# Will this change to a Trainium2 kernel pass its check?

The kernel runs 3 model parts in a row (dino, conformer, roberta) on the 8 cores of one Trainium2 chip. It is written with Tile and Bass and kept as a source tree under src/, which a build step joins into one file. The check builds it, runs it in the instruction-level simulator with the race detector on, and compares the outputs with a reference. The source before the change passes.

## The change

~~~diff
--- a/src/common/rows.py
+++ b/src/common/rows.py
@@ -1,4 +1,4 @@
-from src.common.base import BF16, ENG
+from src.common.base import BF16, ENG, P
 from src.common.order import Disjoint
 from src.common.routes import arms_of
 class RowsOut:
@@ -11,7 +11,7 @@
     def arrived(self, sem="rows", part=None):
         self.m.exchange.wait(sem, [self.image if part is None else part])
     def store(self, view=None):
-        view = view or (lambda t: t[:, :])
+        view = view or (lambda t: t[:, :].rearrange("(a b) n -> b a n", b=P))
         for _ in arms_of(self.m.tc, 0, ENG.SP):
             self.stores.add(self.m.nc.sync.dma_start(out=view(self.out), in_=view(self.image)))
 class DieTiles:
--- a/src/roberta/layers.py
+++ b/src/roberta/layers.py
@@ -8,7 +8,7 @@
     A, ACT, add, B, down, down_both, exp_table, f_add, f_read, f_residual, f_root, f_scale, f_turn, POOL, read,
     residual, root, scale, send_down, Steps, turn, w,
 )
-def _ffn(k, steps, layer):
+def _ffn(k, steps, layer, store_last_layer):
     ffn, scratch = steps.ffn, k.consts.scratch
     if layer == 0:
         for row in ((0, 0), (1, 0), (0, 1), (1, 1), (0, 2), (1, 2)):
@@ -26,6 +26,8 @@
     steps(down_both(A, 3), send_down(A, 0), send_down(A, 1), residual(B))
     ffn.up(1, range(2, 4))
     steps(w(6 if layer else 8))
+    if layer:
+        store_last_layer()
     ffn.up_pipeline(1, range(4, 9))
     steps(f_add(A, 0), f_add(A, 1), f_root(A, on=POOL), f_scale(A, 0), f_scale(A, 1), f_residual(A, on=POOL))
     ffn.up(1, range(9, 10))
@@ -87,9 +89,9 @@
             steps(*FIRST)
         else:
             k.banks.order()
-            steps(*attention(18, 18, lambda s: store_last_layer()) if layer == 1 else attention(12, 16))
+            steps(*attention(18, 18) if layer == 1 else attention(12, 16))
         if layer < NL - 1:
-            _ffn(k, steps, layer)
+            _ffn(k, steps, layer, store_last_layer)
         else:
             _ffn_last(k, steps)
 def store(k):
--- a/src/roberta/orders.py
+++ b/src/roberta/orders.py
@@ -24,9 +24,9 @@
     gelu(A, 1), gelu(A, 7), up2(A, 3), gelu(A, 12), gelu(A, 8), gelu(A, 9), gelu(A, 2), gelu(A, 3), gelu(A, 13),
     gelu(A, 10), gelu(A, 14), gelu(A, 15), gelu(A, 11),
 )
-def attention(after_A, after_B, *beside):
+def attention(after_A, after_B):
     return (
-        send_down(B, 1), V(A, 0), Q(A, 2), Q(A, 0), K(A, 2), w(after_B), *beside, V(A, 1), K(A, 0), V(A, 2), Q(A, 1),
+        send_down(B, 1), V(A, 0), Q(A, 2), Q(A, 0), K(A, 2), w(after_B), V(A, 1), K(A, 0), V(A, 2), Q(A, 1),
         K(A, 1), Q(A, 3), Q_out(A, 0, on=ACT), f_add(B, 0), f_add(B, 1), f_root(B, on=POOL), f_scale(B, 0),
         f_turn(B, 0), f_scale(B, 1), V(A, 3), f_turn(B, 1), f_read(B, 4, on=ACT), K(A, 3), f_turn(B, 2),
         f_residual(B, on=POOL), f_read(B, 5, on=ACT), K_out(A, 1, on=ACT), f_read(B, 0), f_read(B, 1), V(B, 0),
~~~

## Review

The change moves store_last_layer into the layer 1 feed-forward and edits the lines after 80 of src/roberta/layers.py, where attention is scheduled. The question for these lines is how store_last_layer reaches the layer loop and what follows it.

~~~text
$ cat -n src/roberta/layers.py | sed -n '80,140p'
80	def layers(k, store_last_layer):
81	    start(k)
82	    steps = None
83	    for layer in range(NL):
84	        k.arena.enter(f"layer_{layer}")
85	        steps = Steps(k, layer, steps)
86	        if layer == 0:
87	            steps(*FIRST)
88	        else:
89	            k.banks.order()
90	            steps(*attention(18, 18, lambda s: store_last_layer()) if layer == 1 else attention(12, 16))
91	        if layer < NL - 1:
92	            _ffn(k, steps, layer)
93	        else:
94	            _ffn_last(k, steps)
95	def store(k):
96	    for X, ch in GATHERS:
97	        cols = slice(0, D) if X == 0 else col(ch)
98	        view = lambda t: t[:, :].rearrange("(t h p) d -> h p t d", t=4, h=2)[X, :, :, cols]
99	        k.rows_out.arrived(f"rows{X}{ch}", view(k.rows_out.image))
100	        k.rows_out.store(view)
~~~

The change rewrites the default view in RowsOut.store in src/common/rows.py. The question for these lines is what shape the image and out have.

~~~text
$ cat -n src/common/rows.py | sed -n '1,80p'
1	from src.common.base import BF16, ENG
2	from src.common.order import Disjoint
3	from src.common.routes import arms_of
4	class RowsOut:
5	    def __init__(self, m, name, out):
6	        self.m, self.out = m, out
7	        self.image = m.nc.dram_tensor(f"{name}_rows", list(out.shape), BF16)
8	        self.stores = Disjoint(m.tc, "disjoint parts of the output")
9	    def send(self, block_of, src_of, sem="rows", **how):
10	        self.m.exchange.send(lambda r: [(0, self.image[block_of(r)], src_of(r), sem)], "rows_sent", **how)
11	    def arrived(self, sem="rows", part=None):
12	        self.m.exchange.wait(sem, [self.image if part is None else part])
13	    def store(self, view=None):
14	        view = view or (lambda t: t[:, :])
15	        for _ in arms_of(self.m.tc, 0, ENG.SP):
16	            self.stores.add(self.m.nc.sync.dma_start(out=view(self.out), in_=view(self.image)))
17	class DieTiles:
18	    def __init__(self, m, tiles, times):
19	        self.m, self.tiles, self.times, self.sent = m, tiles, times, 0
20	        self.sems = [f"x{j}" for j in range(1, len(tiles))]
21	    def send(self, cols, sent):
22	        self.sent += 1
23	        plan = lambda r: [(r ^ j, t[:, cols], self.tiles[0][:, cols], f"x{j}") for j, t in enumerate(self.tiles) if j]
24	        self.m.exchange.send(plan, sent)
25	        if self.sent == self.times:
26	            for j, sem in enumerate(self.sems, 1):
27	                self.m.exchange.wait(sem, [self.tiles[j]])
~~~

src/roberta/layers.py calls store_last_layer as a parameter and store with its own view; rows.py shows image as a DRAM tensor. The question is where store_last_layer, rows_out, RowsOut and arrived are defined and called across src.

~~~text
$ grep -rnE 'store_last_layer|rows_out|RowsOut|\.arrived\(|layers\(|\.store\(' src
src/dino/down.py:52:            self.store(c)
src/dino/down.py:65:        k.rows_out.send(lambda r: (own(r), slice(0, width)), lambda r: k.onward.tiles[0][:])
src/dino/down.py:67:    k.rows_out.send(lambda r: (own(r), slice(width, KT * P)), lambda r: k.rest_rows[:])
src/dino/down.py:68:    k.rows_out.send(lambda r: (slice(extra_row(r), extra_row(r) + TE), slice(0, KT * P)), lambda r: k.extra_rows[:])
src/dino/down.py:85:    k.rows_out.arrived()
src/dino/side_jobs.py:42:    sec.side.run(lambda: k.vectors.turn(k.pe, bank), lambda: k.vectors.store(k.nc, bank))
src/dino/project.py:33:    Projection(k, what, c, peer).store()
src/dino/plan.py:88:    shared = [k.h2all, k.parts_got, k.rows_out.image, *k.onward.tiles[1:]]
src/dino/ln1.py:112:    q_first.store()
src/dino/ln1.py:173:    v[0].store()
src/dino/ln1.py:178:    v[1].store()
src/dino/ln1.py:186:        v[t].store()
src/schedule.py:5:from src.common.rows import DieTiles, RowsOut
src/schedule.py:35:            layer.rows_out = RowsOut(m, layer.name, layer.out)
src/schedule.py:63:            mlp_1(c, d.rows_out.store)
src/schedule.py:72:            layers(r, c.rows_out.store)
src/common/rows.py:4:class RowsOut:
src/roberta/layers.py:67:    k.rows_out.send(block, mine, sem=f"rows{X}{ch}", sources=[k.fin[X][:, cols]])
src/roberta/layers.py:80:def layers(k, store_last_layer):
src/roberta/layers.py:90:            steps(*attention(18, 18, lambda s: store_last_layer()) if layer == 1 else attention(12, 16))
src/roberta/layers.py:99:        k.rows_out.arrived(f"rows{X}{ch}", view(k.rows_out.image))
src/roberta/layers.py:100:        k.rows_out.store(view)
src/roberta/start.py:25:            c.store(k.nc, ps)
src/roberta/plan.py:43:    k.exchange.open(BLOCK, [*k.recv, k.rows_out.image])
src/roberta/steps.py:36:own_out = step(lambda s, name, on: s.k.hand_over.own.store(s.att, name, on == ACT))
src/roberta/steps.py:37:peer_out = step(lambda s, name, on: s.k.hand_over.peer.store(s.att, name, on == ACT))
src/conformer/params.py:21:    c.blocks[i].store(c.nc, bank)
src/conformer/mlp_1.py:53:def mlp_1(c, store_last_layer):
src/conformer/mlp_1.py:55:    store_last_layer()
src/conformer/mlp_2.py:42:    rows = area.tile([P, D], BF16, name="rows_out")
src/conformer/mlp_2.py:57:    c.rows_out.send(lambda rank: (slice(P * rank, P * (rank + 1)), slice(0, D)), lambda rank: rows[:])
src/conformer/mlp_2.py:58:    c.rows_out.arrived()
src/conformer/plan.py:57:    shared = [*c.halo_recv, c.rows_out.image, *c.h2[1:], *c.part2.values(), *c.onward.shared()]
~~~

The grep showed schedule.py handing d.rows_out.store to mlp_1 and c.rows_out.store to layers. The question is the phase order.

~~~text
$ cat -n src/schedule.py | sed -n '1,80p'
1	import contextlib
2	from src.common.arena import Span
3	from src.common.base import ENG
4	from src.common.machine import Machine
5	from src.common.rows import DieTiles, RowsOut
6	from src.conformer import plan as conformer_plan
7	from src.conformer.attend import attention as conformer_attention
8	from src.conformer.config import Conformer
9	from src.conformer.conv import convolution
10	from src.conformer.mlp_1 import mlp_1, own_slot
11	from src.conformer.mlp_1 import prepare as prepare_conformer
12	from src.conformer.mlp_2 import mlp_2
13	from src.dino import plan as dino_plan
14	from src.dino.attention import attention as dino_attention
15	from src.dino.config import ONWARD_CHUNKS, Dino
16	from src.dino.down import close_rows, down
17	from src.dino.gate_up import gate_up
18	from src.dino.ln1 import ln1
19	from src.dino.oproj import oproj_and_ln2
20	from src.roberta import plan as roberta_plan
21	from src.roberta.config import Roberta
22	from src.roberta.hand_over import HandOver
23	from src.roberta.layers import layers, store
24	from src.roberta.start import prepare as prepare_roberta
25	STAGES = (*dino_plan.STAGES, *conformer_plan.STAGES, *roberta_plan.STAGES)
26	CONSTANTS = {"common.const": Span(0, 2048, STAGES[0], STAGES[-1])}
27	AREAS = {**CONSTANTS, **dino_plan.AREAS, **conformer_plan.AREAS, **roberta_plan.AREAS}
28	BANKS = {**dino_plan.BANKS, **conformer_plan.BANKS}
29	FIRST_BURST = 16
30	def run(tc, ins, outs):
31	    with contextlib.ExitStack() as stack:
32	        m = Machine(tc, stack, AREAS, BANKS, STAGES)
33	        d, c, r = (kind(m, ins[kind.name], out) for kind, out in zip((Dino, Conformer, Roberta), outs))
34	        for layer in (d, c, r):
35	            layer.rows_out = RowsOut(m, layer.name, layer.out)
36	        m.stream.add([*dino_plan.weights(d), *conformer_plan.weights(c), *roberta_plan.weights(r)])
37	        all_stages(m, d, c, r)
38	def all_stages(m, d, c, r):
39	    tc, enter = m.tc, m.arena.enter
40	    enter("ln1")
41	    ln1(d)
42	    enter("attention")
43	    dino_attention(d)
44	    tc.no_sync_barrier()
45	    with tc.manual_schedule(engines={ENG.PE, ENG.SP, ENG.Pool}):
46	        with tc.manual_schedule(engines={ENG.Activation, ENG.DVE}):
47	            enter("oproj")
48	            d.onward = DieTiles(m, conformer_plan.input_tiles(c), ONWARD_CHUNKS)
49	            oproj_and_ln2(d)
50	            enter("gate_up")
51	            gate_up(d, lambda: first_of_conformer(m, c))
52	        tc.no_sync_barrier()
53	        with tc.manual_schedule():
54	            enter("down")
55	            c.load("w_f1down", "w_k", depth=2)
56	            rest = down(d)
57	            enter("hand_over")
58	            own = own_slot(c, lambda: d.rows_stored)
59	            for _ in rest:
60	                next(own)
61	            enter("mlp_1")
62	            close_rows(d)
63	            mlp_1(c, d.rows_out.store)
64	            enter("attend")
65	            conformer_attention(c)
66	            enter("conv")
67	            c.onward = HandOver(r)
68	            convolution(c)
69	            enter("mlp_2")
70	            mlp_2(c, lambda: first_of_roberta(m, r))
71	            enter("layer_0")
72	            layers(r, c.rows_out.store)
73	            store(r)
74	            m.exchange.close()
75	def first_of_conformer(m, c):
76	    prepare_conformer(c)
77	    m.stream.depth = 3
78	    c.load("w_f1up")
79	def first_of_roberta(m, r):
80	    prepare_roberta(r)
~~~

The grep named src/conformer/mlp_1.py as the caller of the dino store and mlp_2.py as the caller of arrived for the conformer. The question is where the conformer rows arrive.

~~~text
$ cat -n src/conformer/mlp_2.py | sed -n '1,59p'
1	from src.common.base import ACTF, ALU, BANK, BF16, F32, P
2	from src.common.evacuate import copy
3	from src.common.norm import rstd_by_sqrt, scale_first, scale_last
4	from src.conformer.attend import keep_warm
5	from src.conformer.config import D, EPS, OUT_GROUPS
6	from src.conformer.mlp import Mlp, flat
7	from src.conformer.residual import turn_of
8	def mlp_2(c, prefetch):
9	    nc = c.nc
10	    mlp = Mlp(c, "f2", c.area("mlp_2"), c.h2)
11	    dst, use = mlp.up_begin(0)
12	    turn_of(c, c.x, c.norm, ("g_f2", "b_f2"), c.h2[0]).run_shared(use)
13	    nc.vector.scalar_tensor_tensor(c.pre[:], c.bias_sum[:], 0.5, c.x[:], op0=ALU.mult, op1=ALU.add)
14	    mlp.share("sent")
15	    c.table(ACTF.Silu)
16	    out_rows(c)
17	    for on_act in (False, True):
18	        c.m.read_sides(on_act)
19	    c.stream.hold(mlp.silu(0, dst))
20	    c.load("w_f2down")
21	    prefetch()
22	    mlp.up_slots_alone((1, 2, 3))
23	    parts = mlp.down_others(c.part2, "sent")
24	    for j in (2, 3):
25	        nc.vector.scalar_tensor_tensor(c.pre[:], flat(c.part2[j]), 0.5, c.pre[:], op0=ALU.mult, op1=ALU.add)
26	    c.table(ACTF.Sqrt)
27	    st = mlp.down_own(c.part2[1], c.pre, c.x)
28	    final_rows(c, st)
29	    c.exchange.sent("sent", [*c.edges, *parts, mlp.h[0]])
30	def out_rows(c):
31	    c.out_rows = {}
32	    for name, tag in (("g_out", "x_hi"), ("b_out", "x_lo")):
33	        to = c.out_rows[name] = c.area("free").tile([P, D], BF16, name=f"{name}_row", tag=tag)
34	        for lo in range(0, D, BANK):
35	            bank = c.psum1(f"{name}{lo}")
36	            c.free.spread(c.pe, name, bank[:], lo)
37	            copy(c.nc, False, to[:, lo : lo + BANK], bank[:])
38	def final_rows(c, st):
39	    nc, area = c.nc, c.area("mlp_2")
40	    keep_warm(c, 3)
41	    gain, bias = c.out_rows["g_out"], c.out_rows["b_out"]
42	    rows = area.tile([P, D], BF16, name="rows_out")
43	    mean, var = st.moments()
44	    t = {}
45	    def first(i):
46	        cols = slice(*OUT_GROUPS[i])
47	        t[i] = area.tile([P, cols.stop - cols.start], F32, name="fin", bufs=2)
48	        scale_first(nc, t[i][:], c.x[:, cols], mean, gain[:, cols])
49	    rstd = rstd_by_sqrt(nc, c.area("small"), var, c.consts.eps[EPS], between=lambda: first(0))
50	    for i, group in enumerate(OUT_GROUPS):
51	        cols = slice(*group)
52	        if i:
53	            first(i)
54	        scale_last(nc, rows[:, cols], t[i][:], rstd, bias[:, cols])
55	        c.onward.group(i, rows[:, cols])
56	    c.onward.send_rows(rows)
57	    c.rows_out.send(lambda rank: (slice(P * rank, P * (rank + 1)), slice(0, D)), lambda rank: rows[:])
58	    c.rows_out.arrived()
59	    c.exchange.sent("rows_sent", [rows, c.onward.own.turned])
~~~

The dino row count is still open, and the new view needs a multiple of P. The question is the values of the constants in src/dino/config.py.

~~~text
$ cat -n src/dino/config.py | sed -n '1,60p'
1	from src.common.base import CORES, P, TOKENS
2	from src.common.machine import Layer
3	T = 1152
4	NT = T // P
5	D = 1536
6	KT = D // P
7	H = 3
8	E = 64
9	HD = H * E
10	VW = E + 2
11	F = 4096
12	TH = T // 2
13	TL = T // CORES
14	G = 2
15	TG = TL // G
16	TE = TL - P
17	FH = F // 2
18	FT = FH // P
19	FC = 512
20	NFC = FH // FC
21	FPC = FC // P
22	DR = 4
23	NDR = FT // DR
24	SPLIT = 8
25	EPS = 1e-6
26	SCALE = 0.125
27	COL_Q01, COL_QK2, COL_K01, COL_V = 0, P, 2 * P, 3 * P
28	BIAS_Q01, BIAS_K01, BIAS_QK2, BIAS_V01, BIAS_V2 = range(5)
29	CHUNKS = ((0, P), (P, P), (2 * P, P), (3 * P, P), (4 * P, E))
30	NC = len(CHUNKS)
31	V_FIRST = 3
32	OUT_CHUNKS = ((0, 4), (4, 2), (6, 2), (8, 4))
33	ONWARD_CHUNKS = 3
34	PART_TILES = 2
35	class Dino(Layer):
36	    name = "dino"
37	def chunk_at(c, peer):
38	    first, n = CHUNKS[c]
39	    if peer:
40	        first = TH if c == NC - 1 else TH + E + first
41	    return slice(first, first + n)
42	def chunk_row(c, side):
43	    return (NC - 1) * 2 * P + E * side if c == NC - 1 else P * (2 * c + side)
44	def extra_row(rank):
45	    return chunk_row(NC - 1, rank % 2) + TE * (rank // 2)
46	def input_shard_spec() -> dict[str, tuple]:
47	    by_head = (None, TOKENS)
48	    return {
49	        "w_q": by_head,
50	        "w_k": by_head,
51	        "w_v": by_head,
52	        "b_q": (TOKENS,),
53	        "b_k": (TOKENS,),
54	        "b_v": (TOKENS,),
55	        "w_gate": (None, "hbm"),
56	        "w_up": (None, "hbm"),
57	        "b_gate": ("hbm",),
58	        "b_up": ("hbm",),
59	        "w_down": ("hbm", None),
60	    }
~~~

src/dino/config.py gives T = 1152 rows and the new view splits them by P. In layers.py the store now runs for any nonzero layer before NL - 1, so the question is the value of NL.

~~~text
$ cat -n src/roberta/config.py | sed -n '1,49p'
1	from src.common.base import BF16, F32, P
2	from src.common.evacuate import copy
3	from src.common.machine import Layer
4	NL = 3
5	T = 256
6	D = 1024
7	H = 8
8	DH = 64
9	DL = H * DH
10	F = 2048
11	KD, KO, KF = D // P, DL // P, F // P
12	VP = 66
13	EPS = 1e-5
14	SCALE = 0.125
15	class Roberta(Layer):
16	    name = "roberta"
17	    def __init__(self, m, ins, out):
18	        super().__init__(m, ins, out)
19	        self.u, self.res, self.fin = {}, {}, {}
20	        self.banks = self.arena.free_banks(4)
21	    def bank(self, shape, dtype=F32, n=1):
22	        return self.banks.take(shape, dtype, n)
23	    def warm(self, n):
24	        ps = self.bank([P, 512])
25	        self.pe.warm(n, ps[:])
26	        self.banks.release(ps)
27	    def evacuate(self, out, ps, on_act, view=None):
28	        copy(self.nc, on_act, out, view(ps) if view else ps[:])
29	        self.banks.release(ps)
30	    def ring_tile(self, name):
31	        return self.area("rings").tile([P, D], BF16, name=name, bufs=2)
32	def half(X):
33	    return slice(P * X, P * (X + 1))
34	COLS = [(0, 512), (512, 1024), (512, 768), (768, 1024), (0, 640), (640, 1024)]
35	def col(ch):
36	    return slice(*COLS[ch])
37	def input_shard_spec() -> dict[str, tuple]:
38	    return {
39	        "w_q": (None, None, "hbm"),
40	        "w_k": (None, None, "hbm"),
41	        "w_v": (None, None, "hbm"),
42	        "b_q": (None, "hbm"),
43	        "b_k": (None, "hbm"),
44	        "b_v": (None, "hbm"),
45	        "w_o": (None, "hbm", None),
46	        "w_up": (None, None, "hbm"),
47	        "b_up": (None, "hbm"),
48	        "w_down": (None, "hbm", None),
49	    }
~~~

roberta/config.py gives NL = 3, so the new call runs for layer 1 and not again, which closes a double store. The question is the value of P in src/common/base.py.

~~~text
$ cat -n src/common/base.py | sed -n '1,23p'
1	import concourse.bass as bass
2	from concourse import mybir
3	BF16 = mybir.dt.bfloat16
4	F32 = mybir.dt.float32
5	INT32 = mybir.dt.int32
6	BYTES = {BF16: 2, F32: 4, INT32: 4}
7	ACTF = mybir.ActivationFunctionType
8	ALU = mybir.AluOpType
9	AXIS_X = mybir.AxisListType.X
10	ENG = mybir.EngineType
11	P = 128
12	BANK = 512
13	CORES = 8
14	DIE = 4
15	ARMS = 128
16	TOKENS = ("core_a", "core_b", "hbm")
17	INSIDE_DIE = TOKENS[1:]
18	def ap_of(tile):
19	    return tile if isinstance(tile, bass.AP) else tile[:]
20	def spread_inner(ap, n):
21	    return ap.unsqueeze(2).to_broadcast([*ap.shape, n])
22	def spread_outer(ap, n):
23	    return ap.unsqueeze(1).to_broadcast([ap.shape[0], n, ap.shape[1]])
~~~

The change moves the store from after w(18) to after w(6), so its place on the SP queue shifts. The question is what Steps and w do.

~~~text
$ cat -n src/roberta/steps.py | sed -n '1,71p'
1	from src.common.base import ACTF
2	from src.roberta.attention import Attention
3	from src.roberta.ffn import Ffn
4	from src.roberta.norm import Norm
5	from src.roberta.start import bias_columns as make_bias_columns
6	from src.roberta.start import first_residual as make_first_residual
7	from src.roberta.start import norm_columns as make_norm_columns
8	A, B = 0, 1
9	ACT, POOL = "ACT", "GpSimd"
10	def step(emit):
11	    return lambda *at, on=None: lambda s: emit(s, *at, on)
12	def both_norms(emit):
13	    return [step(lambda s, X, *at, site=site: emit(s.norm_of(site, X), *at)) for site in range(2)]
14	V = step(lambda s, X, i, on: s.att.v_mm(X, (2 * i, 2 * i + 1)))
15	K = step(lambda s, X, c, on: s.att.qk_mm("w_k", X, (c,)))
16	Q = step(lambda s, X, c, on: s.att.qk_mm("w_q", X, (c,)))
17	S = step(lambda s, X, g, on: s.att.scores(X, g))
18	turn_top = step(lambda s, X, g, on: s.att.max_T(X, g))
19	ST = step(lambda s, X, g, on: s.att.probs_mm(X, g))
20	PV = step(lambda s, X, g, on: s.att.values(X, g))
21	turn_mix = step(lambda s, X, g, on: s.att.mix_T(X, g))
22	R = step(lambda s, X, ch, on: s.att.o_residual(X, ch))
23	O = step(lambda s, X, ch, g, on: s.att.o_mm(X, ch, g))
24	up1 = step(lambda s, X, on: s.ffn.up_first(X))
25	up2 = step(lambda s, X, b, on: s.ffn.up_second(X, b))
26	down = step(lambda s, X, ch, i, on: s.ffn.down_mm(X, ch, range(4 * i, 4 * i + 4)))
27	down_both = step(lambda s, X, i, on: s.ffn.down_both(X, range(4 * i, 4 * i + 4)))
28	own = step(lambda s, name, i, on: s.k.hand_over.own.piece(name, i))
29	peer = step(lambda s, name, i, on: s.k.hand_over.peer.piece(name, i))
30	exps = step(lambda s, X, g, on: s.att.probs_exp(X, g))
31	gelu = step(lambda s, X, c, on: s.ffn.gelu_four(X, *divmod(c, 4)))
32	top = step(lambda s, X, g, on: s.att.row_max(X, g))
33	mix = step(lambda s, X, g, on: s.att.divide(X, g))
34	first_residual = step(lambda s, X, on: make_first_residual(s.k, X))
35	send_down = step(lambda s, X, ch, on: s.ffn_side().ffn.down_send(X, ch))
36	own_out = step(lambda s, name, on: s.k.hand_over.own.store(s.att, name, on == ACT))
37	peer_out = step(lambda s, name, on: s.k.hand_over.peer.store(s.att, name, on == ACT))
38	V_out = step(lambda s, X, on: s.att.v_evac(X, on == ACT))
39	K_out = step(lambda s, X, g, on: s.att.qk_evac("w_k", X, g, on == ACT))
40	Q_out = step(lambda s, X, g, on: s.att.qk_evac("w_q", X, g, on == ACT))
41	copy_top = step(lambda s, X, g, on: s.att.max_T_evac(X, g, on == ACT))
42	copy_mix = step(lambda s, X, g, on: s.att.mix_T_evac(X, g, on == ACT))
43	send_O = step(lambda s, X, ch, on: s.att.o_send(X, ch, on == ACT))
44	add, f_add = both_norms(lambda norm, ch, on: norm.add(ch))
45	root, f_root = both_norms(lambda norm, on: norm.aggregate(on == POOL))
46	scale, f_scale = both_norms(lambda norm, ch, on: norm.normalize(ch))
47	turn, f_turn = both_norms(lambda norm, part, on: norm.transpose(part))
48	read, f_read = both_norms(lambda norm, kk, on: norm.evacuate(kk, on == ACT))
49	residual, f_residual = both_norms(lambda norm, on: norm.residual(on == POOL))
50	w = lambda n: lambda s: s.k.stream.burst(n, s.k.pe.last)
51	warm = lambda n: lambda s: s.k.warm(n)
52	exp_table = lambda s: s.k.table(ACTF.Exp)
53	gelu_table = lambda s: s.k.table(ACTF.Gelu_apprx_tanh)
54	bias_columns = lambda s: make_bias_columns(s.k)
55	norm_columns = lambda s: make_norm_columns(s.k)
56	class Steps:
57	    def __init__(self, k, layer, prev):
58	        self.k, self.layer, self.prev = k, layer, prev
59	        self.att, self.ffn = Attention(k, layer), Ffn(k, layer)
60	        self.norms = {}
61	    def norm(self, site, X):
62	        if (site, X) not in self.norms:
63	            self.norms[site, X] = Norm(self.k, site, self.layer, X)
64	        return self.norms[site, X]
65	    def norm_of(self, site, X):
66	        return (self.ffn_side() if site else self).norm(site, X)
67	    def ffn_side(self):
68	        return self if self.ffn.started or self.prev is None else self.prev
69	    def __call__(self, *order):
70	        for emit in order:
71	            emit(self)
~~~

The store shares the SP engine with whatever the weight stream puts there. The question is what src/common/stream.py issues, on which engine, and what its queue waits for.

~~~text
$ cat -n src/common/stream.py | sed -n '1,68p'
1	from collections import deque
2	from src.common.arena import size_of
3	from src.common.base import BF16, P
4	from src.common.order import follow
5	RING = 8
6	WHY = "leave the DMA queues free"
7	class Weight:
8	    def __init__(self, name, room, shape, sources):
9	        self.name, (self.area, self.byte), self.shape, self.sources = name, room, shape, sources
10	        self.tiles = []
11	    def next_piece(self):
12	        i = len(self.tiles)
13	        t = self.area.place(self.shape, BF16, f"{self.name}_{i}", self.byte + i * size_of(self.shape, BF16))
14	        self.tiles.append(t)
15	        parts = self.sources[i] if isinstance(self.sources[i], list) else [(lambda t: t[:], self.sources[i])]
16	        return t, [(part(t), src() if callable(src) else src) for part, src in parts]
17	    def at(self, j):
18	        piece, i = divmod(j, self.shape[1])
19	        if piece >= len(self.tiles):
20	            raise ValueError(f"piece {piece} of {self.name} is used before it is issued")
21	        return self.tiles[piece][:, i, :]
22	    def whole(self):
23	        assert len(self.sources) == 1
24	        return self.tiles[0]
25	class Stream:
26	    def __init__(self, tc):
27	        self.tc, self.nc = tc, tc.nc
28	        self.sems = [tc.alloc_semaphore(f"stream{i}") for i in range(RING)]
29	        self.last = [i - RING for i in range(RING)]
30	        self.todo, self.sent, self.weights = deque(), [], {}
31	        self.depth, self.held = RING, None
32	    def add(self, weights):
33	        for w in weights:
34	            assert w.name not in self.weights, f"two weights {w.name}"
35	            self.weights[w.name] = w
36	            self.todo.extend([w] * len(w.sources))
37	    def hold(self, inst):
38	        self.held = inst
39	    def burst(self, pieces, behind=None):
40	        return [self._next(self.depth, behind) for _ in range(pieces)]
41	    def run(self, *names, pieces=None, behind=None, depth=None):
42	        loads = []
43	        for name in names:
44	            w = self.weights[name]
45	            for _ in range(pieces or len(w.sources) - len(w.tiles)):
46	                assert self.todo[0] is w, f"{name} is not next in the stream: {self.todo[0].name} is"
47	                d = self.depth if depth is None else depth(len(loads)) if callable(depth) else depth
48	                loads.append(self._next(d, behind))
49	        return loads
50	    def _next(self, depth, behind):
51	        w = self.todo.popleft()
52	        tile, copies = w.next_piece()
53	        sem = self._semaphore(depth)
54	        with self.tc.tile_critical(name=f"load_{w.name}", done={(sem, 16 * len(copies)): [tile]}) as section:
55	            for dst, src in copies:
56	                self.nc.sync.dma_start(out=dst, in_=src).then_inc(sem, 16)
57	        for earlier in {id(i): i for i in (behind, self.held) if i is not None}.values():
58	            follow(self.tc, section, earlier, WHY)
59	        self.sent.append(section)
60	        return section
61	    def _semaphore(self, depth):
62	        n = len(self.sent)
63	        i = self.last.index(n - depth) if n - depth in self.last else self.last.index(min(self.last))
64	        self.last[i] = n
65	        return self.sems[i]
66	def row_pieces(source, per, view="(k p) n -> p k n"):
67	    rows = source.rearrange(view, p=P)
68	    return [rows[:, k : k + per, :] for k in range(0, rows.shape[1], per)]
~~~

The new place of the store is just before ffn.up_pipeline(1, range(4, 9)). The question for src/roberta/ffn.py is whether that code or ffn.up holds an open section, switch or SP instruction around that place.

~~~text
$ cat -n src/roberta/ffn.py | sed -n '1,77p'
1	from src.common.base import ACTF, ALU, BF16, ENG, P
2	from src.common.evacuate import affine, relay
3	from src.common.sums import ColumnSums, side_by_side
4	from src.roberta.config import COLS, KD, KF, NL, T, col, half
5	from src.roberta.norm import send_sums
6	from src.roberta.plan import down, up, up_tiles
7	class Ffn:
8	    def __init__(self, k, layer):
9	        self.k, self.layer = k, layer
10	        self.ps, self.down = {}, {}
11	        self.started = False
12	    def _begin(self):
13	        if not self.started:
14	            self.started = True
15	            self.hT = self.k.area("hidden").tile([P, KF, T], BF16, name="hT")
16	    def up_first(self, X):
17	        k = self.k
18	        self._begin()
19	        for b in range(KF // 4):
20	            self.ps["up", X, b] = k.bank([P, 4, P])
21	        outs = [self.ps["up", X, b][:, i, :] for b in range(KF // 4) for i in range(4)]
22	        weight = lambda kk, c: up(k, self.layer, kk, c)
23	        for kk in range(4):
24	            side_by_side(k.pe, outs, 4, kk, kk == 0, False, weight, k.y_T[:, kk, half(X)])
25	    def up_second(self, X, b):
26	        for i in range(4):
27	            self._sum(X, 4 * b + i, self.ps["up", X, b][:, i, :], range(4, KD), skip_group_check=True)
28	    def _sum(self, X, c, out, kks=range(KD), **how):
29	        k = self.k
30	        tokens = lambda kk: k.y_T[:, kk, half(X)]
31	        return k.pe.sum(out, lambda kk: up(k, self.layer, kk, c), tokens, kks, kks[0] == 0, kks[-1] == KD - 1, **how)
32	    def gelu_four(self, X, b, i):
33	        k, ps = self.k, self.ps["up", X, b]
34	        self._gelu(X, 4 * b + i, ps[:, i, :])
35	        if i == 3:
36	            k.banks.release(ps)
37	    def _gelu(self, X, c, src):
38	        bias = self.k.params.up.col("b_up", KF * self.layer + c)
39	        return affine(self.k.nc, True, self.hT[:, c, half(X)], src, shift=bias, func=ACTF.Gelu_apprx_tanh)
40	    def up(self, X, chunks):
41	        k = self.k
42	        for c in chunks:
43	            ps = k.bank([P, P])
44	            self._sum(X, c, ps[:])
45	            self._gelu(X, c, ps[:])
46	            k.banks.release(ps)
47	    def up_pipeline(self, X, chunks, nb=3):
48	        k = self.k
49	        ps = [k.bank([P, P]) for _ in range(nb)]
50	        units = [(c, i % nb, ENG.Activation) for i, c in enumerate(chunks)]
51	        reads = [*up_tiles(k, self.layer, chunks), k.y_T]
52	        results = lambda c: [self.hT] if c == chunks[-1] else []
53	        fill, empty = lambda c, b: self._sum(X, c, ps[b][:]), lambda c, b: self._gelu(X, c, ps[b][:])
54	        also = [(ENG.Activation, [k.params.up.cols])]
55	        relay(k, f"up_{self.layer}_{X}_{chunks[0]}", units, ps, fill, empty, reads, results, also)
56	        for t in ps:
57	            k.banks.release(t)
58	    def _down_bank(self, X, ch):
59	        self.ps[X, ch] = self.k.bank([P, COLS[ch][1] - COLS[ch][0]])
60	        return self.ps[X, ch]
61	    def down_mm(self, X, ch, kks=range(KF)):
62	        k = self.k
63	        if X not in self.down:
64	            hidden, weight = lambda kk: self.hT[:, kk, half(X)], lambda kk: down(k, self.layer, kk)
65	            self.down[X] = ColumnSums(k, COLS, lambda ch: self._down_bank(X, ch), hidden, weight)
66	        self.down[X].sum(ch, kks, kks[-1] == KF - 1)
67	    def down_both(self, X, kks):
68	        for kk in kks:
69	            for ch in range(2):
70	                self.down_mm(X, ch, (kk,))
71	    def down_send(self, X, ch):
72	        k, u, ps = self.k, self.k.u[1, X], self.ps[X, ch]
73	        k.nc.vector.scalar_tensor_tensor(
74	            out=u[:, col(ch)], in0=k.res[1, X][:, col(ch)], scalar=0.5, in1=ps[:], op0=ALU.mult, op1=ALU.add
75	        )
76	        k.banks.release(ps)
77	        send_sums(k, 1, X, ch, u, last=self.layer == NL - 1)
~~~

ffn.py shows neither a switch nor a section open at the new place. The last question is whether relay in src/common/evacuate.py, which up_pipeline runs right after the store, involves SP.

~~~text
$ cat -n src/common/evacuate.py | sed -n '1,34p'
1	from src.common.base import ACTF, ALU, ENG
2	def copy(nc, on_act, out, in_):
3	    return nc.scalar.copy(out, in_) if on_act else nc.vector.tensor_copy(out, in_)
4	def affine(nc, on_act, out, in_, gain=None, shift=None, func=ACTF.Identity):
5	    if on_act:
6	        bias, scale = (0.0 if shift is None else shift), (1.0 if gain is None else gain)
7	        return nc.scalar.activation(out, in_, func, bias=bias, scale=scale)
8	    assert func == ACTF.Identity
9	    if gain is None:
10	        return nc.vector.tensor_scalar(out, in_, shift, None, ALU.add)
11	    return nc.vector.tensor_scalar(out, in_, gain, shift, ALU.mult, ALU.add)
12	def relay(layer, name, units, banks, fill, empty, reads, results, also=()):
13	    nc, sem = layer.nc, layer.m.counters.sem
14	    engines = {ENG.Activation: nc.scalar, ENG.DVE: nc.vector}
15	    filled, emptied = sem("filled"), {e: sem(f"emptied_{e.name}") for e in engines}
16	    count, in_bank, done = dict.fromkeys(engines, 0), {}, {}
17	    with layer.tc.tile_critical(name=name, done=done):
18	        for n, (unit, bank, engine) in enumerate(units):
19	            if bank in in_bank:
20	                before, value = in_bank[bank]
21	                nc.tensor.wait_ge(emptied[before], value)
22	            fill(unit, bank).then_inc(filled, 1)
23	            engines[engine].wait_ge(filled, n + 1)
24	            empty(unit, bank).then_inc(emptied[engine], 1)
25	            count[engine] += 1
26	            in_bank[bank] = engine, count[engine]
27	            if results(unit):
28	                done.setdefault((emptied[engine], count[engine]), []).extend(results(unit))
29	        done[filled, len(units)] = list(reads)
30	        ends = {e: done.setdefault((emptied[e], n), []) for e, n in count.items() if n}
31	        for tiles in ends.values():
32	            tiles.extend(banks)
33	        for engine, tiles in dict(also).items():
34	            ends[engine].extend(tiles)
~~~

evacuate.py lines 12 to 34 show relay issuing on the PE, Activation and DVE, with no SP instruction in these lines. That closes the queue hazard near the new place as far as it was read. What does the check report for the changed kernel?

## Verdict

1. The change moves the conformer store from after w(18) in attention to after w(6) in layer 1's _ffn, and the default view of RowsOut.store now walks rows in strided order for the dino and conformer stores.
2. Repeated or lost store: roberta/config.py line 4 has NL = 3; _ffn runs for layers 0 and 1, and "if layer" admits layer 1. The store runs once, as before.
3. Shape: dino/config.py line 3 gives T = 1152 = 9 x 128. mlp_2.py line 57 sends 8 blocks of P rows to the conformer image. Both views divide by P, and both sides of the copy use the same view, so each row lands in its own place.
4. Read before arrival: mlp_2.py line 58 calls arrived on the conformer image before schedule.py line 72 calls layers, and schedule.py line 62 runs close_rows before the dino store; down.py line 85 holds arrived, likely inside close_rows.
5. SP queue: the store now follows the burst at layers.py line 28. ffn.py and relay in evacuate.py show no SP instruction or open switch there. The wait behind PE precedes the store in order and likely ends.
6. The heaviest risk is a DMA limit on 1152 strided rows of 3072 bytes. This stays open; store in layers.py uses similar strided views with shorter rows. Likely it passes.

Forecast: passes.

## The check

~~~text
tile_stack_dino_conformer_roberta.py: 50 modules, 3553 lines
Relative error of output 0 in the simulator: 3.047e-03
Relative error of output 1 in the simulator: 4.761e-03
Relative error of output 2 in the simulator: 7.085e-03
1 passed
~~~

## What the pass rests on

The check passed, with relative errors of 3.0e-03 to 7.1e-03, so the strided copies are accepted. What stands in src/dino/down.py from line 80, where close_rows and arrived order the dino store, which was only called likely before?

~~~text
$ cat -n src/dino/down.py | sed -n '76,86p'
76	            d.step(m, part, "late")
77	            if (m, part) == (KT - 1, 1):
78	                send_images(k, False)
79	            yield
80	        d.leave()
81	        send_images(k, True)
82	    return rest()
83	def close_rows(k):
84	    k.exchange.sent("part_sent", [k.parts])
85	    k.rows_out.arrived()
86	    k.exchange.sent("rows_sent", [k.onward.tiles[0], k.rest_rows, k.extra_rows])
~~~

The run of the changed kernel passed without naming a reason. Where does lib/concourse/tile.py define wait_inc, so that the effect of a missing acquire can be read?

~~~text
$ grep -rnE 'def wait_inc|declare_no_dep|acquire:|``acquire``|acquire=' lib/concourse/tile.py
(library or docs, not printed)
~~~

down.py line 85 holds arrived inside close_rows, so the likely statement is now shown, and the grep pointed to lib/concourse/tile.py at 727 for wait_inc. What do lines 727 to 800 say of accesses to a buffer that acquire leaves out?

~~~text
$ cat -n lib/concourse/tile.py | sed -n '727,800p'
(library or docs, not printed)
~~~

The grep also pointed to lib/concourse/tile.py lines 629 to 681 for what acquire implies. What do those lines say of shared_outs buffers that are read without an acquire?

~~~text
$ cat -n lib/concourse/tile.py | sed -n '612,690p'
(library or docs, not printed)
~~~

The docstring of wait_inc in lib/concourse/tile.py says, among other things, that a core's own later reads and writes of the buffers in acquire= wait for the announced arrivals. The docstring of the collective, lines 627 to 630 of the same file, adds that the token alone does not make data ready. Does the dino store fail once down.py line 85 acquires another tile in place of the image?

The reshaped dino store reads the whole image, rows that the cores send by remote DMA to rank 0. down.py line 85 announces those arrivals with the image as acquired buffer, and this orders the SP copy of rows.py line 16 after them. The patch still counts the same arrivals on the same semaphore but acquires k.onward.tiles[1], so the count stays balanced. The store, which follows close_rows, should then be unordered with the remote writes and read rows before they land.

~~~diff
--- a/src/dino/down.py
+++ b/src/dino/down.py
@@ -82,6 +82,6 @@
     return rest()
 def close_rows(k):
     k.exchange.sent("part_sent", [k.parts])
-    k.rows_out.arrived()
+    k.exchange.wait("rows", [k.onward.tiles[1]])
     k.exchange.sent("rows_sent", [k.onward.tiles[0], k.rest_rows, k.extra_rows])
 
~~~

The build likely succeeds and the run fails on worker 1 at the SP copy of rows.py line 16: the race detector raises RaceCondition.

~~~text
tile_stack_dino_conformer_roberta.py: 50 modules, 3553 lines
E   concourse.bass_interp.WorkerRaceCondition: Worker process crashed during simulation: 1 (exit code 1)
E   Worker 1 raised bass_rust.RaceCondition: Multi-core race on dino_rows: prior op issued by core 0, current op issued by core 0 (detected on core 0)
E   READ(dino_rows) without proper synchronization with prior op WRITE(dino_rows) that updates collective_2_88 to 32, but this READ only waited on collective_2_88 >= 16. The current op is SDMA packets on HWDGE queue of SP (qSPDynamicHW) engines 0,1,2,3,4,5,6,7,8,9,10,11,12,13,14,15 (#84 on engine 0).
E   Prior Instruction I-7515 :  PL RemoteDMAHostgenTriggerAnt wait:S[monotonic_254]>=R[Pool_monotonic_254_cnt] out=[dt.bfloat16@dino_rows_set:[[1536, 128], [1, 1024]]] in=[dt.bfloat16@x_0_3306_set:[[1024, 128], [1, 1024]]] local_sem_update=SyncUpdate(sync_type='semaphore', id=112, ant_name='collective_3_88', update_mode='sem-add-imm', update_value=16, update_reg=None) dma_engine_masks=[65535] alu_ops=[0] n_srcs=[1] n_dsts=[1] dst_core_ids=[4] dst_routing_ids=[0] dst_write_sems=[111] dst_write_sem_names=['collective_2_88'] src_core_ids=[256] src_read_sems=[256] src_read_sem_names=['']  layer=timed_kernel
E   Current Instruction I-8257 :  SP DMACopy wait:S[DMAHOSTGEN0_88]>=48 out=[dt.bfloat16@out_0_set:[[1536, 128], [196608, 9], [1, 1536]]] in=[dt.bfloat16@dino_rows_set:[[1536, 128], [196608, 9], [1, 1536]]] queue=qSPDynamicHW mode=Copy oob_is_err=True cce_op=AluOpType.bypass single_packet=False ant_dge_precooked=False  update:S[DMAHW1_88]+=16 layer=timed_kernel
E   Prior WRITE AP: PhysicalAccessPattern(ap=[[1536, 128], [1, 1024]], offset=0, dtype=dt.bfloat16, dynamic_ap_info=None, memref='dino_rows', memsetref='dino_rows_set', shape_register=None, bass_ap=None)
E   Current READ AP: PhysicalAccessPattern(ap=[[1536, 128], [196608, 9], [1, 1536]], offset=0, dtype=dt.bfloat16, dynamic_ap_info=None, memref='dino_rows', memsetref='dino_rows_set', shape_register=None, bass_ap=None)
E   Shadow view of prior WRITE:2053
E   Shadow view of current READ:2094
E   Prior Instruction Traceback:
E     File "test_sim_stack_dino_conformer_roberta.py", line 1161, in test_tile_stack_dino_conformer_roberta
E       _rtest()
E     File "test_sim_stack_dino_conformer_roberta.py", line 867, in test_tile_stack_dino_conformer_roberta
E       _ret = tile_stack_dino_conformer_roberta_kernel(tc, ins, outs)
E     File "src/main.py:10, in tile_stack_dino_conformer_roberta_kernel
E       schedule__run(tc, {layer: of(layer) for layer in SPECS}, outs)
E     File "src/schedule.py:37, in schedule__run
E       schedule__all_stages(m, d, c, r)
E     File "src/schedule.py:59, in schedule__all_stages
E       for _ in rest:
E     File "src/dino/down.py:78, in rest
E       dino_down__send_images(k, False)
E     File "src/dino/down.py:65, in dino_down__send_images
E       k.rows_out.send(lambda r: (own(r), slice(0, width)), lambda r: k.onward.tiles[0][:])
E     File "src/common/rows.py:10, in send
E       self.m.exchange.send(lambda r: [(0, self.image[block_of(r)], src_of(r), sem)], "rows_sent", **how)
E     File "src/common/exchange.py:37, in send
E       self.cc.remote_dma(
E     File "concourse/tile.py", line 1128, in remote_dma
E   Current Instruction Traceback:
E     File "test_sim_stack_dino_conformer_roberta.py", line 1161, in test_tile_stack_dino_conformer_roberta
E       _rtest()
E     File "test_sim_stack_dino_conformer_roberta.py", line 867, in test_tile_stack_dino_conformer_roberta
E       _ret = tile_stack_dino_conformer_roberta_kernel(tc, ins, outs)
E     File "src/main.py:10, in tile_stack_dino_conformer_roberta_kernel
E       schedule__run(tc, {layer: of(layer) for layer in SPECS}, outs)
E     File "src/schedule.py:37, in schedule__run
E       schedule__all_stages(m, d, c, r)
E     File "src/schedule.py:63, in schedule__all_stages
...
E       store_last_layer()
E     File "src/common/rows.py:16, in store
E       self.stores.add(self.m.nc.sync.dma_start(out=view(self.out), in_=view(self.image)))
E   caused by RuntimeError: in instruction I-8257: OpDebugInfo(OpDebugInfoData { op_name: None, tensorizer_id: None, filename: Some("tile_stack_dino_conformer_roberta.py"), lineno: Some(656), bass_funcname: Some("common_rows__RowsOut.store"), kernel_name: Some("test_tile_stack_dino_conformer_roberta:timed_kernel"), 
1 failed
~~~

## Why

The dino store in src/common/rows.py line 16 reads all of dino_rows on the SP queue. In the changed kernel, which passed, src/dino/down.py line 85 announces the rows arrivals with that image as the acquired buffer. When the patch counted the same arrivals but acquired k.onward.tiles[1], worker 1 raised RaceCondition: the strided read had waited only for collective_2_88 >= 16, while an earlier write issued by core 0 brings it to 32. The runs do not isolate the move of the conformer store or the new row order; by the source, NL = 3, "layer < NL - 1" and "if layer" let that store be called in layer 1 alone, and one view serves both sides of the copy. In these runs, the dino copy held with its image acquired at line 85 and raced with another tile acquired instead.

Read before the verdict: src/roberta/layers.py:80-140, src/common/rows.py:1-80, src/schedule.py:1-80, src/conformer/mlp_2.py:1-59, src/dino/config.py:1-60, src/roberta/config.py:1-49, src/common/base.py:1-23, src/roberta/steps.py:1-71, src/common/stream.py:1-68, src/roberta/ffn.py:1-77, src/common/evacuate.py:1-34.
